# Will this change to a Trainium2 kernel pass its check?

The kernel runs 3 model parts in a row (ditl, santa, persimmon) on the 8 cores of one Trainium2 chip. It is written with Tile and Bass and kept as a source tree under src/, which a build step joins into one file. The check builds it, runs it in the instruction-level simulator with the race detector on, and compares the outputs with a reference. The source before the change passes.

## The change

~~~diff
--- a/src/common/env.py
+++ b/src/common/env.py
@@ -10,7 +10,7 @@
     ins: dict
     outs: list
     arena: object
-    loads: object = None
+    stream: object = None
     consts: dict = field(default_factory=dict)
     live: dict = field(default_factory=dict)
     @property
--- /dev/null
+++ b/src/common/stream.py
@@ -0,0 +1,15 @@
+DEPTH = 12
+class Stream:
+    def __init__(self, env):
+        self.env, self.turn = env, 0
+        self.sems = [env.tc.alloc_semaphore(f"load{i}") for i in range(DEPTH)]
+    def load(self, tile, out, source):
+        env, sem = self.env, self.sems[self.turn % DEPTH]
+        self.turn += 1
+        with env.tc.tile_critical(name=f"load{self.turn}", done={(sem, 16): [tile[:]]}):
+            env.nc.sync.dma_start(out=out, in_=source).then_inc(sem, 16)
+    def pieces(self, tile, source, n):
+        step = tile.shape[1] // n
+        for k in range(0, tile.shape[1], step):
+            self.load(tile, tile[:, k : k + step], source[:, k : k + step])
+
--- a/src/ditl/first.py
+++ b/src/ditl/first.py
@@ -1,19 +1,30 @@
 from src.common import norm
 from src.common.env import ALU, F32
 from src.common.flip import rows_to_columns
-from src.common.geometry import P
-from src.ditl.config import EPS, K, WIDTH
+from src.common.geometry import CORES, OWN, P
+from src.ditl.config import EPS, K, MINE, TILES, WIDTH
+def pick(env):
+    nc = env.nc
+    pid = nc.gpsimd.partition_id()
+    mine = env["ident"][:].rearrange("p (r i) -> p r i", r=CORES)[:, pid, :]
+    nc.gpsimd.tensor_copy(env.take("d_pick")[:], mine)
 def all_columns(env, banks, pool, g):
-    nc, x, h = env.nc, env["d_x"], env["d_h1"]
+    nc, x, xn, h = env.nc, env["d_x"], env["d_xn"], env["d_h1"]
     n = len(g.tiles)
     moments = pool.tile([P, n, 2], F32, name="x_moments")
     for t, j in enumerate(g.tiles):
         norm.row_moments(env, pool, moments[:, t, :], x[:, j, :], WIDTH)
     rstd, shift = norm.row_scales(env, pool, moments, n, EPS)
     for t, j in enumerate(g.tiles):
-        nc.vector.tensor_scalar(x[:, j, :], x[:, j, :], rstd[:, t : t + 1], shift[:, t : t + 1], ALU.mult, ALU.add)
-        rows_to_columns(env, banks, x[:, j, :], P, K, lambda ps: nc.any.tensor_copy(h[:, :, j * P : (j + 1) * P], ps[:]))
+        nc.vector.tensor_scalar(xn[:, j, :], x[:, j, :], rstd[:, t : t + 1], shift[:, t : t + 1], ALU.mult, ALU.add)
+        rows_to_columns(env, banks, xn[:, j, :], P, K, lambda ps: nc.scalar.copy(h[:, :, j * P : (j + 1) * P], ps[:]))
 def own_columns(env, banks):
-    xf = env.take("d_xf")
-    rows_to_columns(env, banks, env["d_x_own"][:], P, K, lambda ps: env.nc.vector.tensor_copy(xf[:], ps[:]))
+    xf, x, pick = env.take("d_xf"), env["d_x"], env["d_pick"]
+    for k in range(0, K, 4):
+        ps = banks.next([P, 4, MINE])
+        for c in range(4):
+            for j in range(TILES):
+                rows = x[:, j, (k + c) * P : (k + c + 1) * P]
+                env.nc.tensor.matmul(ps[:, c, j * OWN : (j + 1) * OWN], lhsT=rows, rhs=pick[:], start=True, stop=True)
+        env.nc.vector.tensor_copy(xf[:, k : k + 4, :], ps[:])
 
--- a/src/ditl/load.py
+++ b/src/ditl/load.py
@@ -1,25 +1,19 @@
-from src.common.geometry import OWN, P
-from src.ditl.config import GROUPS, TILES
-def inputs(env, columns):
-    nc, ins = env.nc, env.ins
-    nc.scalar.dma_start(out=env.take("d_cond")[:], in_=ins["ditl_cond"].rearrange("o (n p) -> (o n) p", p=P))
-    w = env.take("d_w_mod")
-    nc.sync.dma_start(out=w[:], in_=ins["ditl_w_mod"].rearrange("(k p) c -> p k c", p=P))
-    x = env.take("d_x")
-    for g in GROUPS:
-        rows = ins["ditl_x"][g.first : g.first + g.cols, :].rearrange("(j p) d -> p j d", p=P)
-        nc.sync.dma_start(out=x[:, g.tiles[0] : g.tiles[-1] + 1, :], in_=rows)
-    own, pid = env.take("d_x_own"), nc.sync.partition_id()
-    for j in range(TILES):
-        rows = ins["ditl_x"][j * P : (j + 1) * P, :].rearrange("(s i) d -> s i d", i=OWN)
-        nc.sync.dma_start(out=own[j * OWN : (j + 1) * OWN, :], in_=rows[pid, :, :])
-    columns.load(env)
-def weights(env):
-    nc, ins = env.nc, env.ins
-    by_k = lambda name: ins[name].rearrange("(k p) c -> p k c", p=P)
+from src.common.geometry import P
+def _by_k(env, name):
+    return env.ins[f"ditl_{name}"].rearrange("(k p) c -> p k c", p=P)
+def rows(env, g):
+    source = env.ins["ditl_x"][g.first : g.first + g.cols, :].rearrange("(j p) d -> p j d", p=P)
+    env.stream.load(env["d_x"], env["d_x"][:, g.tiles[0] : g.tiles[-1] + 1, :], source)
+def condition(env):
+    cond = env.take("d_cond")
+    env.nc.scalar.dma_start(out=cond[:], in_=env.ins["ditl_cond"].rearrange("o (n p) -> (o n) p", p=P))
+def modulation(env):
+    env.stream.pieces(env.take("d_w_mod"), _by_k(env, "w_mod"), 2)
+def input_weights(env):
     w = env.take("d_w_qkv")
     for i, x in enumerate("qkv"):
-        nc.sync.dma_start(out=w[:, :, i, :], in_=by_k(f"ditl_w_{x}"))
+        env.stream.load(w, w[:, :, i, :], _by_k(env, f"w_{x}"))
+def weights(env):
     for name in ("w_o", "w_up", "w_down"):
-        nc.sync.dma_start(out=env.take(f"d_{name}")[:], in_=by_k(f"ditl_{name}"))
+        env.stream.pieces(env.take(f"d_{name}"), _by_k(env, name), 2)
 
--- a/src/ditl/plan.py
+++ b/src/ditl/plan.py
@@ -1,6 +1,6 @@
 from src.common.arena import Region
 from src.common.env import BF16, F32
-from src.common.geometry import CORES, P
+from src.common.geometry import CORES, OWN, P
 from src.ditl.config import GROUPS, HEAD, HEADS, HIDDEN, K, M, MINE, TILES, TOKENS, WIDTH
 def regions():
     out = [
@@ -14,7 +14,8 @@
         Region("d_gain", (P, 16), F32, "start", "d.mod"),
         Region("d_bias", (P, 8), F32, "start", "d.up.c"),
         Region("d_x", (P, TILES, WIDTH), BF16, "start", "start"),
-        Region("d_x_own", (P, WIDTH), BF16, "start", "start"),
+        Region("d_xn", (P, TILES, WIDTH), BF16, "start", "start"),
+        Region("d_pick", (P, OWN), BF16, "start", "start"),
         Region("d_xf", (P, K, MINE), F32, "start", "d.fin.c"),
         Region("d_h1", (P, K, TOKENS), BF16, "start", "d.qkv.c"),
         Region("d_w_mod", (P, K, 768), BF16, "start", "d.mod"),
@@ -29,13 +30,13 @@
     for g in GROUPS:
         n = g.name
         out += [
-            Region(f"d_mix_{n}", (P, CORES, g.own), BF16, f"d.attn.{n}", f"d.out.{n}"),
+            Region(f"d_mix_{n}", (P, CORES, g.own), BF16, f"d.attn.{n}", f"d.attn.{n}"),
             Region(f"d_mixed_{n}", (P, CORES, g.own), BF16, f"d.attn.{n}", f"d.out.{n}"),
             Region(f"d_xr_{n}", (P, K, g.own), BF16, f"d.out.{n}", f"d.out.{n}"),
             Region(f"d_ht_{n}", (P, K, g.own), BF16, f"d.out.{n}", f"d.out.{n}"),
             Region(f"d_h_{n}", (P, CORES, K, g.own), BF16, f"d.out.{n}", f"d.up.{n}"),
             Region(f"d_hid_{n}", (P, M, g.cols), BF16, f"d.up.{n}", f"d.down.{n}"),
-            Region(f"d_part_{n}", (P, CORES, K, g.own), BF16, f"d.down.{n}", f"d.fin.{n}"),
+            Region(f"d_part_{n}", (P, CORES, K, g.own), BF16, f"d.down.{n}", f"d.down.{n}"),
             Region(f"d_parts_{n}", (P, CORES, K, g.own), BF16, f"d.down.{n}", f"d.fin.{n}"),
             Region(f"d_y_{n}", (P, K, g.own), BF16, f"d.fin.{n}", "d.write"),
         ]
--- a/src/persimmon/attend.py
+++ b/src/persimmon/attend.py
@@ -1,17 +1,17 @@
 from concourse import mybir
 from src.common.env import ACT, ALU, BF16, F32
 from src.common.geometry import P
-from src.persimmon.config import BLOCKS, FRAME, SCALE, SEQS
+from src.persimmon.config import BLOCKS, CHUNK, FRAME, SCALE, SEQS
 X = mybir.AxisListType.X
-def flip_keys(env, banks, rows, first, count):
-    nc, keys = env.nc, env["p_keys"]
-    for b in range(0, count, 3):
+def flip_keys(env, banks, c):
+    nc, rows = env.nc, env[f"p_keys{c}"]
+    cols = env.take(f"p_keys{c}")
+    for b in range(0, CHUNK, 3):
         ps = banks.next([P, 3, BLOCKS, P], BF16)
         for i in range(3):
             for block in range(BLOCKS):
-                pair = rows[:, b + i, 2 * block : 2 * block + 2, :].rearrange("s h e -> s (h e)")
-                nc.tensor.transpose(ps[:, i, block, :], pair, env["ident"][:])
-        nc.any.tensor_copy(keys[:, first + b : first + b + 3, :, :], ps[:])
+                nc.tensor.transpose(ps[:, i, block, :], rows[:, b + i, block, :], env["ident"][:])
+        nc.any.tensor_copy(cols[:, b : b + 3, :, :], ps[:])
 def pairs_of_q(env, banks):
     nc, out, v_cols = env.nc, env["p_q_pairs"], env.take("p_v_cols")
     for block in range(BLOCKS):
@@ -24,11 +24,12 @@
             nc.vector.tensor_copy(out[rows, block, h, :SEQS], ps[rows, 0, :])
         nc.vector.tensor_copy(v_cols[:, block, :], ps[:, 1, :])
 def scores(env, banks, pool):
-    nc, keys, q, out = env.nc, env["p_keys"], env["p_q_pairs"], env["p_s_cols"]
+    nc, q, out = env.nc, env["p_q_pairs"], env["p_s_cols"]
     ps = banks.next([P, BLOCKS, 2, FRAME])
     for b in range(SEQS):
         for block in range(BLOCKS):
-            nc.tensor.matmul(ps[:, block, :, b], lhsT=keys[:, b, block, :], rhs=q[:, block, :, b], start=True, stop=True)
+            keys = env[f"p_keys{b // CHUNK}"][:, b % CHUNK, block, :]
+            nc.tensor.matmul(ps[:, block, :, b], lhsT=keys, rhs=q[:, block, :, b], start=True, stop=True)
     nc.vector.tensor_copy(out[:, :, :, :SEQS], ps[:, :, :, :SEQS])
     prod = pool.tile([SEQS, 4, 64], F32, name="p_prod")
     qkv = env["p_qk"]
--- a/src/persimmon/load.py
+++ b/src/persimmon/load.py
@@ -3,20 +3,28 @@
 from src.common.env import BF16, F32
 from src.common.geometry import P
 from src.persimmon.config import CHUNK, FRAME, SEQS
-def cache(env, name, tile, first, at):
+def _cache(env, name, c):
     source = env.ins[f"persimmon_{name}"].rearrange("b h s e -> s b h e")
-    env.nc.sync.dma_start(out=tile[:, at : at + CHUNK, :, :], in_=source[:, first : first + CHUNK, :, :])
+    return source[:, CHUNK * c : CHUNK * (c + 1), :, :]
+def keys(env):
+    for c in range(SEQS // CHUNK):
+        tile = env.take(f"p_keys{c}")
+        env.stream.load(tile, tile[:].rearrange("s b c (h e) -> s b (c h) e", h=2), _cache(env, "k_past", c))
+def values(env):
+    tile = env.take("p_v_past")
+    for c in range(SEQS // CHUNK):
+        env.stream.load(tile, tile[:, CHUNK * c : CHUNK * (c + 1), :, :], _cache(env, "v_past", c))
 def weights(env):
-    nc, ins = env.nc, env.ins
+    nc, ins, by_k = env.nc, env.ins, lambda x: env.ins[f"persimmon_w_{x}"].rearrange("(k p) c -> p k c", p=P)
     w, b = env.take("p_w_qkv"), env.take("p_b_qkv")
     for i, x in enumerate("qkv"):
-        nc.sync.dma_start(out=w[:, :, i, :], in_=ins[f"persimmon_w_{x}"].rearrange("(k p) c -> p k c", p=P))
-        nc.scalar.dma_start(out=b[:, i, :], in_=ins[f"persimmon_b_{x}"][:].partition_broadcast(SEQS))
-    nc.sync.dma_start(out=env.take("p_w_o")[:], in_=ins["persimmon_w_o"].rearrange("(k p) c -> p k c", p=P))
+        env.stream.load(w, w[:, :, i, :], by_k(x))
+        nc.gpsimd.dma_start(out=b[:, i, :], in_=ins[f"persimmon_b_{x}"][:].partition_broadcast(SEQS))
+    env.stream.pieces(env.take("p_w_o"), by_k("o"), 1)
     turn, gains = env.take("p_turn"), env.take("p_gains")
     for i, (x, g) in enumerate((("cos", "g_qn"), ("sin", "g_kn"))):
-        nc.scalar.dma_start(out=turn[:, i, :], in_=ins[f"persimmon_{x}"][0, :].partition_broadcast(SEQS))
-        nc.scalar.dma_start(out=gains[:, i, :], in_=ins[f"persimmon_{g}"][:].partition_broadcast(SEQS))
+        nc.gpsimd.dma_start(out=turn[:, i, :], in_=ins[f"persimmon_{x}"][0, :].partition_broadcast(SEQS))
+        nc.gpsimd.dma_start(out=gains[:, i, :], in_=ins[f"persimmon_{g}"][:].partition_broadcast(SEQS))
 def tables(env):
     pair, row = np.arange(P)[:, None], np.arange(FRAME)[None, :]
     consts.load_table(env, "p_ident_f32", np.eye(P), F32)
--- a/src/persimmon/plan.py
+++ b/src/persimmon/plan.py
@@ -6,9 +6,7 @@
     early = [
         ("p_rows", (P, P), BF16, "start", "start"),
         ("p_cols", (P, 34), F32, "start", "end"),
-        ("p_k0", (P, CHUNK, HEADS, 64), BF16, "p.keys", "p.keys"),
-        ("p_k1", (P, CHUNK, HEADS, 64), BF16, "p.keys", "p.keys"),
-        ("p_keys", (P, SEQS, BLOCKS, P), BF16, "p.keys", "p.attn"),
+        *((f"p_keys{c}", (P, CHUNK, BLOCKS, P), BF16, "d.mod", "p.attn") for c in range(SEQS // CHUNK)),
         ("p_v_past", (P, SEQS, HEADS, 64), BF16, "s.down.5", "p.attn"),
         ("p_w_qkv", (P, K, 3, OWN), BF16, "s.up.a", "p.qkv"),
         ("p_w_o", (P, K, OWN), BF16, "s.up.a", "end"),
--- a/src/santa/load.py
+++ b/src/santa/load.py
@@ -3,12 +3,9 @@
     return env.ins[f"santa_{name}"].rearrange("(k p) c -> p k c", p=P)
 def input_weights(env):
     w = env.take("s_w_in")
-    env.nc.sync.dma_start(out=w[:, :, 0:2, :].rearrange("p k m c -> p k (m c)"), in_=_by_k(env, "w_q"))
+    env.stream.load(w, w[:, :, 0:2, :].rearrange("p k m c -> p k (m c)"), _by_k(env, "w_q"))
     for i, x in enumerate("kv"):
-        env.nc.sync.dma_start(out=w[:, :, 2 + i, :], in_=_by_k(env, f"w_{x}"))
+        env.stream.load(w, w[:, :, 2 + i, :], _by_k(env, f"w_{x}"))
 def in_pieces(env, name, pieces):
-    tile, source = env.take(f"s_{name}"), _by_k(env, name)
-    step = tile.shape[1] // pieces
-    for k in range(0, tile.shape[1], step):
-        env.nc.sync.dma_start(out=tile[:, k : k + step, :], in_=source[:, k : k + step, :])
+    env.stream.pieces(env.take(f"s_{name}"), _by_k(env, name), pieces)
 
--- a/src/santa/plan.py
+++ b/src/santa/plan.py
@@ -7,11 +7,11 @@
         Region("s_rows", (P, P), BF16, "start", "start"),
         Region("s_cols", (P, 108), F32, "start", "s.down.5"),
         Region("s_vec_bf", (P, 108), BF16, "s.fold", "s.fold.up"),
-        Region("s_w_in", (P, K, 4, P), BF16, "d.attn.a", "s.fold"),
+        Region("s_w_in", (P, K, 4, P), BF16, "d.mod", "s.fold"),
         Region("s_w_one", (P, HALF, 4, P), BF16, "s.fold", "s.q.b"),
         Region("s_bias", (P, 4), F32, "s.fold", "s.attn.b"),
         Region("s_up_bias", (P, M), F32, "s.fold", "s.up.b"),
-        Region("s_w_o", (P, K, WIDTH), BF16, "d.up.a", "s.out.b"),
+        Region("s_w_o", (P, K, WIDTH), BF16, "d.qkv.a", "s.out.b"),
         Region("s_w_up", (P, K, HIDDEN), BF16, "d.up.c", "s.up.b"),
         Region("s_w_down", (P, M, WIDTH), BF16, "s.up.a", "s.down.2"),
         Region("s_k", (P, TOKENS), BF16, "s.norm.a", "s.attn.b"),
@@ -29,7 +29,7 @@
             Region(f"s_v_in_{n}", (P, len(g.tiles), HEAD), BF16, f"s.norm.{n}", f"s.norm.{n}"),
             Region(f"s_n1_{n}", (P, HALF, g.own), BF16, f"s.norm.{n}", f"s.norm.{n}"),
             Region(f"s_h1_{n}", (P, CORES, HALF, g.own), BF16, f"s.norm.{n}", f"s.q.{n}"),
-            Region(f"s_mix_{n}", (P, CORES, HEADS, g.own), BF16, f"s.attn.{n}", f"s.out.{n}"),
+            Region(f"s_mix_{n}", (P, CORES, HEADS, g.own), BF16, f"s.attn.{n}", f"s.attn.{n}"),
             Region(f"s_mixed_{n}", (P, CORES, HEADS, g.own), BF16, f"s.attn.{n}", f"s.out.{n}"),
             Region(f"s_xr_{n}", (P, K, g.own), BF16, f"s.out.{n}", f"s.out.{n}"),
             Region(f"s_ht_{n}", (P, K, g.own), BF16, f"s.out.{n}", f"s.out.{n}"),
@@ -38,7 +38,7 @@
             Region(f"s_yrows_{n}", (g.own, WIDTH), BF16, f"s.fin.{g.tiles[-1]}", "s.write.a"),
             Region(f"s_every_{n}", (P, len(g.tiles), WIDTH), BF16, f"s.write.{n}", f"s.write.{n}"),
         ]
-    out += [Region(f"s_part_{j}", (P, CORES, K, 16), BF16, f"s.down.{j}", f"s.fin.{j}") for j in range(TILES)]
+    out += [Region(f"s_part_{j}", (P, CORES, K, 16), BF16, f"s.down.{j}", f"s.down.{j}") for j in range(TILES)]
     out += [Region(f"s_parts_{j}", (P, CORES, K, 16), BF16, f"s.down.{j}", f"s.fin.{j}") for j in range(TILES)]
     out += [Region(f"s_w{i}", (P, TILES, 384), BF16, "s.attn.a", "s.attn.b") for i in range(2)]
     out += [Region(f"s_diag{i}", (P, 3, P), BF16, "s.attn.a", "s.attn.b") for i in range(2)]
--- a/src/schedule.py
+++ b/src/schedule.py
@@ -2,6 +2,7 @@
 from src.common.arena import Banks, Slots
 from src.common.columns import Columns
 from src.common.geometry import P
+from src.common.stream import Stream
 from src.ditl import attend as d_attend
 from src.ditl import first as d_first
 from src.ditl import load as d_load
@@ -30,8 +31,8 @@
     "start", "d.mod", "d.qkv.a", "d.qkv.b", "d.qkv.c", "d.attn.a", "d.attn.b", "d.out.a", "d.attn.c", "d.out.b", "d.out.c",
     "d.up.a", "d.up.b", "d.down.a", "d.down.b", "s.fold", "d.up.c", "d.down.c", "s.fold.up", "d.fin.a", "s.norm.a", "d.fin.b", "s.norm.b",
     "p.keys", "d.fin.c", "s.q.a", "s.attn.a", "s.q.b", "s.out.a", "s.attn.b", "s.out.b", "d.write", "s.up.a", "s.up.b",
-    "s.down.5", "s.fin.5", "s.down.3", "s.fin.3", "s.down.4", "s.fin.4", "s.down.0", "s.fin.0", "s.down.1", "s.fin.1",
-    "s.down.2", "s.fin.2", "s.write.b", "s.write.a", "p.qkv", "p.attn", "p.out", "end",
+    "s.down.5", "s.fin.5", "p.qkv", "p.attn", "p.out", "s.down.3", "s.fin.3", "s.down.4", "s.fin.4", "s.down.0", "s.fin.0", "s.down.1", "s.fin.1",
+    "s.down.2", "s.fin.2", "s.write.b", "s.write.a", "end",
 )
 def regions():
     return consts.regions("start", "end") + d_regions() + s_regions() + p_regions()
@@ -62,12 +63,15 @@
         yield "start", self.start
         for g in D_GROUPS:
             yield "start", lambda: d_first.all_columns(env, wide, pool, g)
+            if g.name == "a":
+                yield "start", lambda: modulation.compute(env, misc, pool, self.d_columns)
         yield "start", lambda: d_first.own_columns(env, wide)
+        yield "d.mod", lambda: (s_load.input_weights(env), p_load.keys(env))
         yield "d.mod", self.modulate
+        yield "d.qkv.a", lambda: s_load.in_pieces(env, "w_o", 8)
         yield "d.qkv.a", self.start_attention
         for g in D_GROUPS:
             yield f"d.qkv.{g.name}", lambda: d_attend.project(env, wide, g)
-        yield "d.attn.a", lambda: s_load.input_weights(env)
         def d_attention(name):
             return f"d.attn.{name}", lambda: d_attend.attend(env, roles, pool, self.scratch["d"], d[name])
         def d_output(name):
@@ -78,7 +82,6 @@
         yield d_attention("c")
         yield d_output("b")
         yield d_output("c")
-        yield "d.up.a", lambda: s_load.in_pieces(env, "w_o", 8)
         yield "d.up.a", lambda: d_mlp.up(env, wide, d["a"])
         yield "d.up.b", lambda: d_mlp.up(env, wide, d["b"])
         yield "d.down.a", lambda: d_mlp.down(env, wide, d["a"])
@@ -109,28 +112,37 @@
         yield "s.up.a", lambda: (p_load.weights(env), p_load.tables(env))
         yield "s.up.a", lambda: s_mlp.up(env, wide, s["a"])
         yield "s.up.b", lambda: s_mlp.up(env, wide, s["b"])
-        yield "s.down.5", self.values
+        yield "s.down.5", self.start_down
         for j in (5, 3, 4, 0, 1, 2):
             yield f"s.down.{j}", lambda: s_mlp.down(env, wide, j)
             yield f"s.fin.{j}", lambda: s_mlp.finish(env, misc, j)
+            if j == 5:
+                yield "p.qkv", self.persimmon_rows
+                yield "p.attn", self.persimmon_attention
+                yield "p.out", lambda: p_out.project_out(env, misc)
         yield "s.write.b", lambda: s_mlp.write(env, roles["pair"], s["b"])
         yield "s.write.a", lambda: s_mlp.write(env, roles["pair"], s["a"])
-        yield "p.qkv", self.persimmon_rows
-        yield "p.attn", self.persimmon_attention
-        yield "p.out", lambda: p_out.project_out(env, wide)
     def start(self):
         env, misc = self.env, self.roles["misc"]
+        env.stream = Stream(env)
+        for name in ("d_x", "d_xn", "d_h1"):
+            env.take(name)
+        d_load.rows(env, D_GROUPS[0])
+        d_load.condition(env)
         consts.load(env)
-        d_load.inputs(env, self.d_columns)
-        self.s_columns.load(env)
-        self.p_columns.load(env)
+        self.d_columns.load(env)
+        d_load.modulation(env)
+        d_load.input_weights(env)
+        d_load.rows(env, D_GROUPS[1])
+        d_load.rows(env, D_GROUPS[2])
         d_load.weights(env)
-        for columns in (self.d_columns, self.s_columns, self.p_columns):
+        d_first.pick(env)
+        self.d_columns.flip(env, misc)
+        for columns in (self.s_columns, self.p_columns):
+            columns.load(env)
             columns.flip(env, misc)
-        env.take("d_h1")
     def modulate(self):
         env, misc, pool, columns = self.env, self.roles["misc"], self.pool, self.d_columns
-        modulation.compute(env, misc, pool, columns)
         modulation.spread(env)
         bias, w, w_up = env.take("d_bias"), env["d_w_qkv"], env["d_w_up"]
         first = columns.at["ditl_b_q"][0]
@@ -154,18 +166,11 @@
         s_out.project_out(env, misc, g)
         s_out.spread(env, misc, self.pool, self.s_columns, g)
     def keys(self):
-        env = self.env
-        env.take("p_keys")
         for c in range(SEQS // CHUNK):
-            rows = env.take(f"p_k{c % 2}")
-            p_load.cache(env, "k_past", rows, CHUNK * c, 0)
-            p_attend.flip_keys(env, self.roles["keys"], rows, CHUNK * c, CHUNK)
-    def values(self):
-        env = self.env
-        env.take("s_y")
-        v = env.take("p_v_past")
-        for c in range(SEQS // CHUNK):
-            p_load.cache(env, "v_past", v, CHUNK * c, CHUNK * c)
+            p_attend.flip_keys(self.env, self.roles["keys"], c)
+    def start_down(self):
+        self.env.take("s_y")
+        p_load.values(self.env)
     def persimmon_rows(self):
         env = self.env
         p_load.zeros(env)
~~~

## Review

The change replaces plain Tile loads with a new Stream class built on tile_critical and twelve semaphores. Memory placement is likely in src/common/arena.py and the order in src/schedule.py. How does src/common/arena.py place regions and slots in SBUF, when does take create a tile, and what happens where two lifetimes overlap?

~~~text
$ cat -n src/common/arena.py | sed -n '1,75p'
1	from dataclasses import dataclass
2	from concourse import bass, mybir
3	SBUF_BYTES = 179 * 1024
4	BANK_BYTES = 2048
5	BANKS = 8
6	ALIGN = 32
7	@dataclass(frozen=True)
8	class Region:
9	    name: str
10	    shape: tuple
11	    dtype: object
12	    first: str
13	    last: str
14	    at: int = -1
15	    @property
16	    def bytes(self):
17	        n = mybir.dt.size(self.dtype)
18	        for extent in self.shape[1:]:
19	            n *= extent
20	        return -(-n // ALIGN) * ALIGN
21	def lay_out(regions, stages):
22	    when = {s: i for i, s in enumerate(stages)}
23	    placed, offsets = [], {}
24	    for r in sorted(regions, key=lambda r: (r.at < 0, -r.bytes, when[r.first] - when[r.last])):
25	        lo, hi = when[r.first], when[r.last]
26	        assert lo <= hi, r
27	        busy = sorted((a, b) for a, b, x, y in placed if x <= hi and lo <= y)
28	        at = 0 if r.at < 0 else r.at
29	        if r.at < 0:
30	            for a, b in busy:
31	                if at + r.bytes <= a:
32	                    break
33	                at = max(at, b)
34	        assert r.at < 0 or not any(a < at + r.bytes and at < b for a, b in busy), f"{r.name} meets another region"
35	        assert at + r.bytes <= SBUF_BYTES, f"{r.name} ends at byte {at + r.bytes}"
36	        placed.append((at, at + r.bytes, lo, hi))
37	        assert r.name not in offsets, r.name
38	        offsets[r.name] = at
39	    return offsets
40	class Arena:
41	    def __init__(self, tc, stack, regions, stages):
42	        self.regions = {r.name: r for r in regions}
43	        self.offsets = lay_out(regions, stages)
44	        self.when, self.now = {s: i for i, s in enumerate(stages)}, 0
45	        self.strays = set()
46	        self.sbuf = stack.enter_context(tc.tile_pool(name="arena", bufs=1))
47	        self.psum = stack.enter_context(tc.tile_pool(name="banks", bufs=1, space=bass.MemoryType.PSUM))
48	    def enter(self, stage):
49	        assert self.when[stage] >= self.now, f"{stage} comes too late"
50	        self.now = self.when[stage]
51	    def check(self, name):
52	        r = self.regions[name]
53	        if not self.when[r.first] <= self.now <= self.when[r.last]:
54	            stage = next(s for s, i in self.when.items() if i == self.now)
55	            self.strays.add(f"{name} lives {r.first}..{r.last}, used in {stage}")
56	    def take(self, name):
57	        r = self.regions[name]
58	        return self.sbuf.tile(list(r.shape), r.dtype, name=name, offset=self.offsets[name])
59	    def bank(self, first, shape, dtype, name):
60	        return self.psum.tile(shape, dtype, name=name, offset=first * BANK_BYTES)
61	class Banks:
62	    def __init__(self, arena, firsts, name):
63	        self.arena, self.firsts, self.name, self.turn = arena, firsts, name, 0
64	    def next(self, shape, dtype=mybir.dt.float32):
65	        first = self.firsts[self.turn % len(self.firsts)]
66	        self.turn += 1
67	        return self.arena.bank(first, shape, dtype, self.name)
68	class Slots:
69	    def __init__(self, arena, names):
70	        self.arena, self.names, self.turn = arena, names, 0
71	    def next(self, shape=None, dtype=None):
72	        r = self.arena.regions[self.names[self.turn % len(self.names)]]
73	        self.arena.check(r.name)
74	        self.turn += 1
75	        return self.arena.sbuf.tile(list(shape or r.shape), dtype or r.dtype, name=r.name, offset=self.arena.offsets[r.name])
~~~

src/common/arena.py lays regions out first fit by stage interval under 179 KiB, and its take makes a tile at a fixed offset. What does the old src/schedule.py order around the Persimmon stages, and which PSUM banks do the roles hold?

~~~text
$ cat -n src/schedule.py | sed -n '1,80p'
1	from src.common import consts
2	from src.common.arena import Banks, Slots
3	from src.common.columns import Columns
4	from src.common.geometry import P
5	from src.ditl import attend as d_attend
6	from src.ditl import first as d_first
7	from src.ditl import load as d_load
8	from src.ditl import mlp as d_mlp
9	from src.ditl import modulation
10	from src.ditl import out as d_out
11	from src.ditl.config import COLUMNS as D_COLUMNS
12	from src.ditl.config import GROUPS as D_GROUPS
13	from src.ditl.plan import regions as d_regions
14	from src.persimmon import attend as p_attend
15	from src.persimmon import load as p_load
16	from src.persimmon import out as p_out
17	from src.persimmon import rows as p_rows
18	from src.persimmon.config import CHUNK, SEQS
19	from src.persimmon.config import COLUMNS as P_COLUMNS
20	from src.persimmon.plan import regions as p_regions
21	from src.santa import attend as s_attend
22	from src.santa import fold, project
23	from src.santa import load as s_load
24	from src.santa import mlp as s_mlp
25	from src.santa import out as s_out
26	from src.santa.config import COLUMNS as S_COLUMNS
27	from src.santa.config import GROUPS as S_GROUPS
28	from src.santa.plan import regions as s_regions
29	STAGES = (
30	    "start", "d.mod", "d.qkv.a", "d.qkv.b", "d.qkv.c", "d.attn.a", "d.attn.b", "d.out.a", "d.attn.c", "d.out.b", "d.out.c",
31	    "d.up.a", "d.up.b", "d.down.a", "d.down.b", "s.fold", "d.up.c", "d.down.c", "s.fold.up", "d.fin.a", "s.norm.a", "d.fin.b", "s.norm.b",
32	    "p.keys", "d.fin.c", "s.q.a", "s.attn.a", "s.q.b", "s.out.a", "s.attn.b", "s.out.b", "d.write", "s.up.a", "s.up.b",
33	    "s.down.5", "s.fin.5", "s.down.3", "s.fin.3", "s.down.4", "s.fin.4", "s.down.0", "s.fin.0", "s.down.1", "s.fin.1",
34	    "s.down.2", "s.fin.2", "s.write.b", "s.write.a", "p.qkv", "p.attn", "p.out", "end",
35	)
36	def regions():
37	    return consts.regions("start", "end") + d_regions() + s_regions() + p_regions()
38	class Run:
39	    def __init__(self, env, stack):
40	        self.env, arena = env, env.arena
41	        self.pool = stack.enter_context(env.tc.tile_pool(name="small", bufs=1))
42	        self.roles = {
43	            "s1": Banks(arena, (0, 2), "s1"), "s2": Banks(arena, (4, 5), "s2"), "pv": Banks(arena, (6,), "pv"),
44	            "misc": Banks(arena, (7,), "misc"), "wide": Banks(arena, (0, 1, 2, 3, 4, 5, 6), "wide"),
45	            "keys": Banks(arena, (5, 6), "keys"), "pair": Banks(arena, (0, 2), "pair"),
46	        }
47	        self.scratch = {
48	            tag: {
49	                "w": Slots(arena, (f"{tag}_w0", f"{tag}_w1")), "diag": Slots(arena, (f"{tag}_diag0", f"{tag}_diag1")),
50	                "mrow": Slots(arena, tuple(f"{tag}_mrow{i}" for i in range(6))),
51	            }
52	            for tag in "ds"
53	        }
54	        self.d_columns, self.s_columns, self.p_columns = (
55	            Columns(table, f"{tag}_rows", f"{tag}_cols") for table, tag in ((D_COLUMNS, "d"), (S_COLUMNS, "s"), (P_COLUMNS, "p"))
56	        )
57	    def steps(self):
58	        env, roles, pool, s_cols = self.env, self.roles, self.pool, self.s_columns
59	        misc, wide = roles["misc"], roles["wide"]
60	        d = {g.name: g for g in D_GROUPS}
61	        s = {g.name: g for g in S_GROUPS}
62	        yield "start", self.start
63	        for g in D_GROUPS:
64	            yield "start", lambda: d_first.all_columns(env, wide, pool, g)
65	        yield "start", lambda: d_first.own_columns(env, wide)
66	        yield "d.mod", self.modulate
67	        yield "d.qkv.a", self.start_attention
68	        for g in D_GROUPS:
69	            yield f"d.qkv.{g.name}", lambda: d_attend.project(env, wide, g)
70	        yield "d.attn.a", lambda: s_load.input_weights(env)
71	        def d_attention(name):
72	            return f"d.attn.{name}", lambda: d_attend.attend(env, roles, pool, self.scratch["d"], d[name])
73	        def d_output(name):
74	            return f"d.out.{name}", lambda: (d_out.project_out(env, misc, pool, d[name]), d_out.spread(env, misc, pool, self.d_columns, d[name]))
75	        yield d_attention("a")
76	        yield d_attention("b")
77	        yield d_output("a")
78	        yield d_attention("c")
79	        yield d_output("b")
80	        yield d_output("c")
~~~

In src/schedule.py wide holds banks 0 to 6 and misc bank 7, and p.qkv, p.attn and p.out stand last before end. Stream relies on tile_critical with a done map, which nothing printed has explained so far. Which pages under docs/ explain its done map, the semaphore count that readers wait for, and the use of one semaphore by several criticals?

~~~text
$ grep -rnE 'done=|tile_critical' docs
(library or docs, not printed)
~~~

The docs grep pointed to programming-models/02-tile.md lines 118 to 160. What do lines 116 to 162 of that page say of done counts per section, shared semaphores, and DMAs in flight together on one?

~~~text
$ cat -n docs/trainium-docs/programming-models/02-tile.md | sed -n '84,162p'
(library or docs, not printed)
~~~

The page says done values count from section entry, sections may share a semaphore, and an increment waits for the previous count to complete. The changed plan shows p_keys0 to p_keysN live from d.mod to p.attn, while the changed flip_keys reads the old tile as rows after take has made a second tile of that name on the same bytes. What does the Tile page say about accesses to a tile after its bytes went to a later tile?

~~~text
$ grep -rnE 'offset=|after (its|the tile'"'"'s|it is|being) release|released|stale|reuses? (the|its) bytes|overlapp' docs/trainium-docs/programming-models/02-tile.md
(library or docs, not printed)
~~~

Line 48 of the Tile page says a tile's first write waits for the last use of tiles written earlier on its bytes; so each copy into cols waits for all transposes of rows, while role keys owns banks 5 and 6. What do lines 46 to 66 say exactly of that write?

~~~text
$ cat -n docs/trainium-docs/programming-models/02-tile.md | sed -n '44,68p'
(library or docs, not printed)
~~~

A chunk of more than six sequences would need a third PSUM bank in flip_keys, since each bank tile holds three. What are SEQS, CHUNK, BLOCKS and FRAME in src/persimmon/config.py?

~~~text
$ cat -n src/persimmon/config.py | sed -n '1,16p'
1	WIDTH = 2048
2	K = WIDTH // 128
3	SEQS = 48
4	HEADS = 4
5	BLOCKS = 2
6	OWN = HEADS * 64
7	FRAME = 64
8	EPS = 1e-5
9	SCALE = 0.125
10	TURNED = 16
11	CHUNK = 6
12	COLUMNS = (("persimmon_g_a", 16), ("persimmon_b_a", 16), ("persimmon_b_o", 2))
13	SHARDS = {
14	    "persimmon_w_q": 1, "persimmon_b_q": 0, "persimmon_w_k": 1, "persimmon_b_k": 0, "persimmon_w_v": 1, "persimmon_b_v": 0,
15	    "persimmon_k_past": 1, "persimmon_v_past": 1, "persimmon_w_o": 1, "persimmon_b_o": 0,
16	}
~~~

CHUNK is 6, so flip_keys needs two bank tiles of three sequences, which banks 5 and 6 supply before the first copy must land; bytes per partition of a bank tile are 3*2*128*2 = 1536. project_out now gets misc, bank 7 alone; how many bank tiles does src/persimmon/out.py hold together?

~~~text
$ cat -n src/persimmon/out.py | sed -n '1,22p'
1	from src.common import exchange
2	from src.common.env import ALU
3	from src.common.flip import columns_to_rows
4	from src.common.geometry import CORES, P
5	from src.common.linear import few_tokens
6	from src.persimmon.config import BLOCKS, K, SEQS
7	def residual(env, columns):
8	    nc, own = env.nc, env.take("p_x_own")
9	    pid = nc.sync.partition_id()
10	    nc.sync.dma_start(out=own[:], in_=env["p_x"][:].rearrange("p (r c) t -> p r c t", r=CORES)[:, pid, :, :])
11	    for c in range(BLOCKS):
12	        nc.vector.tensor_scalar(own[:, c, :], own[:, c, :], columns.of(env, "persimmon_b_o", c), None, ALU.add)
13	def project_out(env, banks):
14	    nc, mix, every, y, rows, w = env.nc, env["p_mix"], env.take("p_mix_all"), env.take("p_y"), env.take("p_yrows"), env["p_w_o"]
15	    exchange.gather_columns(env, every[:], mix[:])
16	    def evacuate(m, ps):
17	        nc.vector.tensor_add(y[:], ps[:], env["p_x_own"][:])
18	    few_tokens(env, banks, lambda k, m: w[:, k, m * P : (m + 1) * P], K, BLOCKS, lambda k: every[:, k // BLOCKS, k % BLOCKS, :], SEQS, evacuate, per_bank=BLOCKS)
19	    columns_to_rows(env, banks, y, SEQS, BLOCKS, lambda ps: nc.vector.tensor_copy(rows[:], ps[:]))
20	    all_y = env.take("p_every")
21	    exchange.gather(env, all_y[:], rows[:], "R f c -> S f R c")
22	    nc.sync.dma_start(out=env.outs[2][:, :], in_=all_y[:].rearrange("f r c -> f (r c)"))
~~~

In src/persimmon/out.py the bank tiles follow one another through evacuations, so bank 7 alone can serve if few_tokens uses one. The stages p.qkv, p.attn and p.out now stand between s.fin.5 and s.down.3. Which tiles does src/santa/mlp.py write in down, finish and write, and does finish for tile 5 hand Persimmon its input before p.qkv reads it?

~~~text
$ cat -n src/santa/mlp.py | sed -n '1,39p'
1	from src.common import exchange
2	from src.common.env import ACT
3	from src.common.flip import columns_to_rows
4	from src.common.geometry import CORES, OWN, P, in_token_order, token_order
5	from src.common.linear import accumulate, add_blocks, features_by_tokens
6	from src.santa.config import GROUPS, K, M
7	def up(env, banks, g):
8	    hid, h, w, bias, n = env.take(f"s_hid_{g.name}"), env[f"s_h_{g.name}"], env["s_w_up"], env["s_up_bias"], len(g.tiles)
9	    def evacuate(m, ps):
10	        out = token_order(hid[:, m, :], n)
11	        env.nc.scalar.activation(out, in_token_order(ps[:], n), ACT.Gelu_apprx_tanh, bias=bias[:, m : m + 1])
12	    features_by_tokens(env, banks, lambda k, m: w[:, k, m * P : (m + 1) * P], K, M, lambda k: h[:, :, k, :], g.cols, evacuate)
13	def down(env, banks, j):
14	    g = GROUPS[j // 3]
15	    part, hid, w, at = env.take(f"s_part_{j}"), env[f"s_hid_{g.name}"], env["s_w_down"], (j % 3) * P
16	    for m in range(0, K, 4):
17	        ps = banks.next([P, 4, P])
18	        for i in range(4):
19	            col = (m + i) * P
20	            accumulate(env, ps[:, i, :], [(w[:, k, col : col + P], hid[:, k, at : at + P]) for k in range(M)])
21	        out = part[:, :, m : m + 4, :].rearrange("p r m i -> p m r i")
22	        env.nc.any.tensor_copy(out, ps[:].rearrange("p m (r i) -> p m r i", r=CORES))
23	    exchange.scatter_columns(env, env.take(f"s_parts_{j}")[:], part[:])
24	def finish(env, banks, j):
25	    at = slice(OWN * j, OWN * j + OWN)
26	    x, y, parts = env["s_xf"][:, :, at], env["s_y"][:, :, at], env[f"s_parts_{j}"]
27	    def evacuate(ps):
28	        env.nc.vector.tensor_add(y, ps[:].rearrange("p (k t) -> p k t", k=K), x)
29	    add_blocks(env, banks, parts[:].rearrange("p r k t -> p r (k t)"), K * OWN, evacuate)
30	    if j == GROUPS[-1].tiles[-1]:
31	        first = env.take("p_y1")
32	        env.nc.vector.tensor_copy(first[:], y)
33	        exchange.gather_columns(env, env.take("p_y1_all")[:], first[:])
34	def write(env, banks, g):
35	    nc, n = env.nc, len(g.tiles)
36	    rows, every = env.take(f"s_yrows_{g.name}"), env.take(f"s_every_{g.name}")
37	    columns_to_rows(env, banks, env["s_y"][:, :, g.mine], g.own, K, lambda ps: nc.any.tensor_copy(rows[:], ps[:]))
38	    exchange.gather(env, every[:], rows[:], "R (j i) n -> S (R i) j n", j=n)
39	    nc.sync.dma_start(out=env.outs[1][g.first : g.first + g.cols, :].rearrange("(j p) n -> p j n", p=P), in_=every[:])
~~~

finish for tile 5 gathers p_y1_all before p.qkv is traced. project_out now hands misc, with bank 7 alone, to few_tokens and columns_to_rows. How many bank tiles does few_tokens in src/common/linear.py keep unevacuated with per_bank=BLOCKS?

~~~text
$ cat -n src/common/linear.py | sed -n '1,20p'
1	from src.common.geometry import P
2	def accumulate(env, ps, pairs):
3	    last = len(pairs) - 1
4	    for i, (lhsT, rhs) in enumerate(pairs):
5	        env.nc.tensor.matmul(ps, lhsT=lhsT, rhs=rhs, start=i == 0, stop=i == last)
6	def features_by_tokens(env, banks, weight, k_tiles, m_tiles, act, cols, evacuate):
7	    for m in range(m_tiles):
8	        ps = banks.next([P, cols])
9	        accumulate(env, ps[:], [(weight(k, m), act(k)) for k in range(k_tiles)])
10	        evacuate(m, ps)
11	def few_tokens(env, banks, weight, k_tiles, m_tiles, act, n, evacuate, per_bank=8):
12	    for m in range(0, m_tiles, per_bank):
13	        ps = banks.next([P, per_bank, n])
14	        for i in range(per_bank):
15	            accumulate(env, ps[:, i, :], [(weight(k, m + i), act(k)) for k in range(k_tiles)])
16	        evacuate(m, ps)
17	def add_blocks(env, banks, recv, n, evacuate):
18	    ps = banks.next([P, n])
19	    accumulate(env, ps[:], [(env["ident"][:], recv[:, r, :]) for r in range(recv.shape[1])])
20	    evacuate(ps)
~~~

few_tokens takes one bank tile for BLOCKS = 2. Persimmon is now traced before Santa tiles 3, 4, 0, 1 and 2 finish. Does src/persimmon/rows.py read anything but p_y1_all and its own tiles, such as s_y columns that are written only later?

~~~text
$ cat -n src/persimmon/rows.py | sed -n '1,50p'
1	from concourse import mybir
2	from src.common.env import ALU, F32
3	from src.common.geometry import P
4	from src.common.norm import column_norm
5	from src.common.rsqrt import rsqrt
6	from src.persimmon.config import EPS, HEADS, K, OWN, SEQS, TURNED
7	QK = 2 * HEADS
8	def columns_of_x(env, banks, pool, columns):
9	    nc, x, xn, h = env.nc, env.take("p_x"), env.take("p_xn"), env.take("p_h")
10	    view = lambda ap: ap.rearrange("p k (r i) -> p k r i", r=3)
11	    nc.vector.tensor_copy(view(x[:]), env["p_y1_all"][:, 5:8, :, :].rearrange("p r k i -> p k r i"))
12	    column_norm(env, banks, pool, xn[:], x[:], x, K, SEQS, EPS)
13	    column = lambda name: columns.of(env, name).unsqueeze(2).to_broadcast([P, K, SEQS])
14	    nc.vector.tensor_mul(xn[:], xn[:], column("persimmon_g_a"))
15	    nc.vector.tensor_add(h[:], xn[:], column("persimmon_b_a"))
16	def project(env, banks):
17	    nc, h, w, out, bias = env.nc, env["p_h"], env["p_w_qkv"], env.take("p_qkv"), env["p_b_qkv"]
18	    for lo, hi in ((0, 2), (2, 3)):
19	        ps = banks.next([SEQS, (hi - lo) * OWN])
20	        for k in range(K):
21	            nc.tensor.matmul(ps[:], lhsT=h[:, k, :], rhs=w[:, k, lo:hi, :].rearrange("p a c -> p (a c)"), start=k == 0, stop=k == K - 1)
22	        flat = out[:, lo:hi, :, :].rearrange("f a h e -> f (a h e)")
23	        nc.vector.tensor_add(flat, ps[:], bias[:SEQS, lo:hi, :].rearrange("f a c -> f (a c)"))
24	def head_norms(env, pool):
25	    nc, x, sq = env.nc, env["p_qkv"], env.take("p_sq")
26	    qk = x[:, 0:2, :, :]
27	    nc.vector.tensor_mul(sq[:], qk, qk)
28	    mean = pool.tile([SEQS, QK], F32, name="p_mean")
29	    nc.vector.tensor_reduce(mean[:], sq[:].rearrange("f a h e -> f (a h) e"), axis=mybir.AxisListType.X, op=ALU.add)
30	    nc.vector.tensor_scalar(mean[:], mean[:], 1.0 / 64, EPS, ALU.mult, ALU.add)
31	    root = pool.tile([SEQS, QK], F32, name="p_root")
32	    rsqrt(env, pool, root[:], mean[:], [SEQS, QK])
33	    flat = qk.rearrange("f a h e -> f (a h) e")
34	    nc.vector.tensor_mul(flat, flat, root[:].unsqueeze(2).to_broadcast([SEQS, QK, 64]))
35	    gains = env["p_gains"][:SEQS, :, :].unsqueeze(2).to_broadcast([SEQS, 2, HEADS, 64])
36	    nc.vector.tensor_mul(qk, qk, gains)
37	def turn(env, pool):
38	    nc, n = env.nc, TURNED
39	    heads = env["p_qkv"][:, 0:2, :, :].rearrange("f a h e -> f (a h) e")
40	    lo, hi = heads[:, :, 0:n], heads[:, :, n : 2 * n]
41	    cos = env["p_turn"][:SEQS, 0, :].unsqueeze(1).to_broadcast([SEQS, QK, n])
42	    sin = env["p_turn"][:SEQS, 1, :].unsqueeze(1).to_broadcast([SEQS, QK, n])
43	    parts = [pool.tile([SEQS, QK, n], F32, name=f"p_part{i}") for i in range(4)]
44	    for part, x, y in zip(parts, (lo, hi, hi, lo), (cos, sin, cos, sin)):
45	        nc.vector.tensor_mul(part[:], x, y)
46	    nc.vector.tensor_sub(lo, parts[0][:], parts[1][:])
47	    nc.vector.tensor_add(hi, parts[2][:], parts[3][:])
48	    out = env.take("p_qk")
49	    nc.vector.tensor_copy(out[:].rearrange("f a c -> f (a c)"), heads.rearrange("f q e -> f (q e)"))
50	    nc.vector.tensor_copy(env.take("p_v_rows")[:], env["p_qkv"][:, 2, :, :].rearrange("f h e -> f (h e)"))
~~~

src/persimmon/rows.py takes x from p_y1_all at lines 10 to 11.

## Verdict

1. The change moves loads into done= criticals, fetches weights and keys early, flips keys in place, selects own rows by matmul, and puts p.qkv, p.attn and p.out right after s.fin.5. Plain Tile DMAs and separate tiles guarded these before.
2. Semaphores: 02-tile.md lines 147 and 157 count from section entry and hold an increment until the previous count is complete. That settles the twelve shared semaphores.
3. In-place flip, the heaviest risk: line 48 makes each first write of cols wait for the last read of rows. CHUNK is 6, three sequences per bank tile, so two tiles fill banks 5 and 6 and both transpose batches can precede the copies. A third batch would have deadlocked; none exists.
4. Persimmon order: finish for tile 5 gathers p_y1_all, which rows.py line 11 reads; bank 7 suffices for few_tokens.
5. The GpSimd dynamic slice, nc.scalar.copy and the split-and-merge rearrange remain open and weigh less. Outcome: likely passes.

Forecast: passes.

## The check

~~~text
tile_stack_ditl_santa_persimmon.py: 36 modules, 1285 lines
Relative error of output 0 in the simulator: 2.283e-03
Relative error of output 1 in the simulator: 4.652e-03
Relative error of output 2 in the simulator: 5.291e-03
1 passed
~~~

## What the pass rests on

The check passed, with output 2 at a relative error of 5.291e-03, so the in-place flip of the keys works, though a pass does not show why. Does the build refuse the kernel when the role keys has bank 5 alone, one bank fewer than the two batches of three sequences in a chunk?

flip_keys takes a second tile p_keys{c} on the bytes of rows. The first copy into it must wait for the last transpose that reads rows. With CHUNK = 6 and three sequences per bank tile, banks 5 and 6 let both batches of transposes run before a copy. With bank 5 alone, the second batch waits for the first copy to free the bank, and that copy waits for the second batch to finish reading rows. Tile's scheduler should find this cycle at the build and report a deadlock on tile slots.

~~~diff
--- a/src/schedule.py
+++ b/src/schedule.py
@@ -43,7 +43,7 @@
         self.roles = {
             "s1": Banks(arena, (0, 2), "s1"), "s2": Banks(arena, (4, 5), "s2"), "pv": Banks(arena, (6,), "pv"),
             "misc": Banks(arena, (7,), "misc"), "wide": Banks(arena, (0, 1, 2, 3, 4, 5, 6), "wide"),
-            "keys": Banks(arena, (5, 6), "keys"), "pair": Banks(arena, (0, 2), "pair"),
+            "keys": Banks(arena, (5,), "keys"), "pair": Banks(arena, (0, 2), "pair"),
         }
         self.scratch = {
             tag: {
~~~

Likely a deadlock at the build: Tile's scheduler should stop on tile slots or releases, with a keys bank tile and the tile p_keys0 or another p_keys chunk waiting on each other; nothing should run in the simulator.

~~~text
tile_stack_ditl_santa_persimmon.py: 36 modules, 1285 lines
E   concourse.bass_interp.DeadlockException: Deadlock detected!
E   Tile p_w_qkv_3739 (needed by I-5737, InstRemoteWaitInc from src/common/stream.py:9) is waiting for a slot of tag 'offset=32768 bytes=24576 bufs=1 align_bytes=32' of pool 'arena' (bufs=1); live tiles on the bytes of that tag's free slots: s_w_o_677.
E   Tile p_pick_row_3769 (needed by I-3770, InstDMACopy from src/common/consts.py:16) is waiting for a slot of tag 'offset=170496 bytes=128 bufs=1 align_bytes=32' of pool 'arena' (bufs=1); live tiles on the bytes of that tag's free slots: s_bias_1955.
E   Tile keys_2519 (needed by I-2520, InstMatmult from src/persimmon/attend.py:13) is waiting for a slot of tag 'offset=10240 bytes=2048 bufs=1 align_bytes=32' of pool 'banks' (bufs=1); all of that tag's slots are held by keys_2511.
E   Tile p_keys0_2510 (needed by I-2518, BassInstAnyTensorCopy from src/persimmon/attend.py:14) is waiting for a slot of tag 'offset=145408 bytes=3072 bufs=1 align_bytes=32' of pool 'arena' (bufs=1); all of that tag's slots are held by p_keys0_550.
E   Tile p_v_past_4067 (needed by I-5757, InstRemoteWaitInc from src/common/stream.py:9) is waiting for a slot of tag 'offset=57344 bytes=24576 bufs=1 align_bytes=32' of pool 'arena' (bufs=1); live tiles on the bytes of that tag's free slots: s_w_o_677, s_w_up_2047.
E   Tile p_ident_f32_3767 (needed by I-3768, InstDMACopy from src/common/consts.py:16) is waiting for a slot of tag 'offset=144896 bytes=512 bufs=1 align_bytes=32' of pool 'arena' (bufs=1); live tiles on the bytes of that tag's free slots: d_y_b_2413.
E   Tile p_b_qkv_3740 (needed by I-3745, InstDMACopy from src/persimmon/load.py:22) is waiting for a slot of tag 'offset=143360 bytes=1536 bufs=1 align_bytes=32' of pool 'arena' (bufs=1); live tiles on the bytes of that tag's free slots: d_y_b_2413, s_k_2324.
E   Tile s2_2716 (needed by I-2717, InstMatmult from src/common/attention.py:34) is waiting for a slot of tag 'offset=8192 bytes=2048 bufs=1 align_bytes=32' of pool 'banks' (bufs=1); all of that tag's slots are held by s2_2706.
E   Tile p_gains_3762 (needed by I-3764, InstDMACopy from src/persimmon/load.py:27) is waiting for a slot of tag 'offset=170240 bytes=256 bufs=1 align_bytes=32' of pool 'arena' (bufs=1); live tiles on the bytes of that tag's free slots: d_y_c_2647.
E   Tile p_pick_head_3771 (needed by I-3772, InstDMACopy from src/common/consts.py:16) is waiting for a slot of tag 'offset=169984 bytes=256 bufs=1 align_bytes=32' of pool 'arena' (bufs=1); live tiles on the bytes of that tag's free slots: d_y_c_2647.
E   Tile s_w0_2687 (needed by I-2710, InstActivation from src/common/attention.py:38) is waiting for a slot of tag 'offset=112640 bytes=4608 bufs=1 align_bytes=32' of pool 'arena' (bufs=1); live tiles on the bytes of that tag's free slots: s_h1_a_2331.
E   If the tiles on a line above must be live at the same time, raise bufs= for their tag or give some of them another tag.
E   If tiles on the same bytes must be live at the same time, give one of them other bytes, for example with offset= or a larger ring window.
Core 0 deadlocked waiting for tile slot p_w_qkv_3739 (space=SB, bytes=3145728, tag=Some("offset=32768 bytes=24576 bufs=1 align_bytes=32_arena_95")) in I-5737
Core 0 deadlocked waiting for tile slot p_pick_row_3769 (space=SB, bytes=16384, tag=Some("offset=170496 bytes=128 bufs=1 align_bytes=32_arena_95")) in I-3770
Core 0 deadlocked waiting for tile slot keys_2519 (space=PSUM, bytes=262144, tag=Some("offset=10240 bytes=2048 bufs=1 align_bytes=32_banks_98")) in I-2520
Core 0 deadlocked waiting for tile slot p_keys0_2510 (space=SB, bytes=393216, tag=Some("offset=145408 bytes=3072 bufs=1 align_bytes=32_arena_95")) in I-2518
Core 0 deadlocked waiting for tile slot p_v_past_4067 (space=SB, bytes=3145728, tag=Some("offset=57344 bytes=24576 bufs=1 align_bytes=32_arena_95")) in I-5757
Core 0 deadlocked waiting for tile slot p_ident_f32_3767 (space=SB, bytes=65536, tag=Some("offset=144896 bytes=512 bufs=1 align_bytes=32_arena_95")) in I-3768
Core 0 deadlocked waiting for tile slot p_b_qkv_3740 (space=SB, bytes=196608, tag=Some("offset=143360 bytes=1536 bufs=1 align_bytes=32_arena_95")) in I-3745
Core 0 deadlocked waiting for tile slot p_b_qkv_3740 (space=SB, bytes=196608, tag=Some("offset=143360 bytes=1536 bufs=1 align_bytes=32_arena_95")) in I-3750
Core 0 deadlocked waiting for tile slot p_b_qkv_3740 (space=SB, bytes=196608, tag=Some("offset=143360 bytes=1536 bufs=1 align_bytes=32_arena_95")) in I-3755
Core 0 deadlocked waiting for tile slot s2_2716 (space=PSUM, bytes=262144, tag=Some("offset=8192 bytes=2048 bufs=1 align_bytes=32_banks_98")) in I-2717
Core 0 deadlocked waiting for tile slot p_gains_3762 (space=SB, bytes=32768, tag=Some("offset=170240 bytes=256 bufs=1 align_bytes=32_arena_95")) in I-3764
Core 0 deadlocked waiting for tile slot p_gains_3762 (space=SB, bytes=32768, tag=Some("offset=170240 bytes=256 bufs=1 align_bytes=32_arena_95")) in I-3766
Core 0 deadlocked waiting for tile slot p_pick_head_3771 (space=SB, bytes=32768, tag=Some("offset=169984 bytes=256 bufs=1 align_bytes=32_arena_95")) in I-3772
Core 0 deadlocked waiting for tile slot s_w0_2687 (space=SB, bytes=589824, tag=Some("offset=112640 bytes=4608 bufs=1 align_bytes=32_arena_95")) in I-2710
(cores stuck: [0]; every core's waits and its program are in check.log)
1 failed
~~~

## Why

In src/persimmon/attend.py, flip_keys takes a second p_keys tile on the bytes of the one it reads. CHUNK is 6 and each bank tile holds three sequences, so a chunk makes two batches of transposes, on banks 5 and 6. With bank 5 alone, Tile's scheduler reported a deadlock at the build: keys_2519, needed by a transpose, waited for a slot held by keys_2511, while p_keys0_2510, needed by the copy that empties keys_2511, waited for one held by p_keys0_550, which the transposes read. The runs do not isolate the load semaphores, the moved Persimmon stages or the GpSimd loads. Two banks for a chunk's two batches held with separate row tiles before the change and with shared bytes after it, and one bank with shared bytes failed.

Read before the verdict: src/common/arena.py:1-75, src/schedule.py:1-80, docs/trainium-docs/programming-models/02-tile.md:84-162, docs/trainium-docs/programming-models/02-tile.md:44-68, src/persimmon/config.py:1-16, src/persimmon/out.py:1-22, src/santa/mlp.py:1-39, src/common/linear.py:1-20, src/persimmon/rows.py:1-50.
